# Will this change to a Trainium2 kernel pass its check?

The kernel runs 3 model parts in a row (f5, fnetb, gmlpl) on the 8 cores of one Trainium2 chip. It is written with Tile and Bass and kept as a source tree under src/, which a build step joins into one file. The check builds it, runs it in the instruction-level simulator with the race detector on, and compares the outputs with a reference. The source before the change passes.

## The change

~~~diff
--- a/src/common/consts.py
+++ b/src/common/consts.py
@@ -3,7 +3,7 @@
 from src.common.stream import BIAS_BYTES
 PLAN = [
     ("twice_f", 1024, "start", "end"), ("ident", 256, "start", "end"), ("ones", 1024, "start", "end"),
-    ("ones_f", 512, "start", "end"), ("minus_half", 32, "start", "end"), ("fold_f", 256, "start", "end"),
+    ("ones_f", 512, "start", "end"), ("zeros", 1024, "start", "end"), ("minus_half", 32, "start", "end"), ("fold_f", 256, "start", "end"),
     ("fold", 128, "start", "end"), ("bias_rows", BIAS_BYTES, "start", "end"),
 ]
 class Consts:
@@ -18,6 +18,8 @@
         nc.vector.tensor_copy(self.ident[:], self.twice_f[:, 0:128])
         self.ones = env.sb("ones", [128, 512])
         nc.vector.memset(self.ones[:], 1.0)
+        self.zeros = env.sb("zeros", [128, 512])
+        nc.gpsimd.memset(self.zeros[:], 0.0)
         self.ones_f = env.sb("ones_f", [128, 128], F32)
         nc.vector.memset(self.ones_f[:], 1.0)
         self.minus_half = env.sb("minus_half", [128, 8], F32)
--- a/src/common/norms.py
+++ b/src/common/norms.py
@@ -1,11 +1,14 @@
 from src.common.env import ALU, F32
-def stats(env, src, groups, tag, ps_bank):
+from src.common.warm import warm
+def stats(env, src, groups, tag, ps_bank, keep_warm=0, warm_bank=7):
     nc, n = env.nc, 128 // groups
     every = env.sb(f"{tag}_ev", [128, 6 * groups], F32)
     nc.vector.bn_stats(every[:, 0:6], src)
     ps = env.ps(f"{tag}_ps", ps_bank, (128, 6 * (groups - 1)))
     for s in range(1, groups):
         nc.tensor.matmul(ps[:, 6 * s - 6:6 * s], env.consts.twice_f[:, s * n:s * n + 128], every[:, 0:6], start=True, stop=True)
+    if keep_warm:
+        warm(env, keep_warm, warm_bank)
     nc.vector.tensor_copy(every[:, 6:], ps[:])
     mv = env.sb(f"{tag}_mv", [128, 2], F32)
     nc.vector.bn_aggr(mv[:], every[:])
--- a/src/common/warm.py
+++ b/src/common/warm.py
@@ -1,5 +1,5 @@
 def warm(env, n, bank, size=512):
-    ps = env.ps("warm", bank)
+    ps, zeros = env.ps("warm", bank), env.consts.zeros
     for _ in range(n):
-        env.nc.tensor.matmul(ps[:, 0:size], env.consts.ident[:], env.consts.ones[:, 0:size], start=True, stop=True)
+        env.nc.tensor.matmul(ps[:, 0:size], zeros[:, 0:128], zeros[:, 0:size], start=True, stop=True)
 
--- a/src/f5/attention.py
+++ b/src/f5/attention.py
@@ -1,59 +1,62 @@
 from concourse import mybir
 from src.common.env import ACT, ALU, F32
 from src.f5 import config as C
-TILES = [(g, q) for g in range(3) for q in range(2)]
-def cols(tile):
-    g, q = tile
+UNITS = [(h, g) for g in (1, 2, 0) for h in range(2)]
+def cols(g, q):
     return slice(256 * g + q, 256 * g + 256, 2)
-def maximum(env, q, k, h, j, neg):
+def maxima(env, unit, q_a, k_a, neg):
+    nc, (h, g) = env.nc, UNITS[unit]
+    for q in range(2):
+        ps = env.ps("s_ps", 2 * q, (128, 2, 512))
+        for u in range(2):
+            nc.tensor.matmul(ps[:, u, 0:384], q_a[h][:, cols(g, q)], k_a[h][:, 384 * u:384 * u + 384], start=True, stop=True)
+        nc.vector.tensor_reduce(neg[:, 2 * unit + q:2 * unit + q + 1], ps[:, :, 0:384], mybir.AxisListType.XY, ALU.max, negate=True)
+def append(env, unit, neg, q_a):
+    nc, (h, g) = env.nc, UNITS[unit]
+    ps = env.ps("m_ps", 6, (1, 2, 128))
+    for q in range(2):
+        nc.tensor.matmul(ps[:, q, :], neg[:, 2 * unit + q:2 * unit + q + 1], env.consts.ident[:], start=True, stop=True)
+    nc.scalar.copy(q_a[h][64:65, 256 * g:256 * g + 256].rearrange("a (p q) -> a q p", q=2), ps[:])
+def weights(env, unit, q_a, k_a, p):
+    nc, (h, g) = env.nc, UNITS[unit]
+    for i in range(0, 6, 2):
+        ps = env.ps("e_ps", 4 + (3 * unit + i // 2) % 2, (128, 2, 256))
+        for j in range(2):
+            nc.tensor.matmul(ps[:, j, :], k_a[h][:, 128 * (i + j):128 * (i + j) + 128], q_a[h][:, 256 * g:256 * g + 256], start=True, stop=True)
+        nc.scalar.activation(p[h][:, i:i + 2, 256 * g:256 * g + 256], ps[:], ACT.Exp, scale=0.125)
+def product(env, unit, ps, p, v):
+    h, g = UNITS[unit]
+    for q in range(2):
+        for i in range(6):
+            env.nc.tensor.matmul(ps[:, q, h, :], p[h][:, i, cols(g, q)], v[:, i, h, :], start=i == 0, stop=i == 5)
+def finish(env, ps, out):
     nc = env.nc
-    ps = env.ps("s_ps", 2 * (j % 2), (128, 2, 512))
-    for u in range(2):
-        nc.tensor.matmul(ps[:, u, 0:384], q[h][:, cols(TILES[j])], k[h][:, 384 * u:384 * u + 384], start=True, stop=True)
-    nc.vector.tensor_reduce(neg[:, 6 * h + j:6 * h + j + 1], ps[:, :, 0:384], mybir.AxisListType.XY, ALU.max, negate=True)
-def append_maxima(env, neg, h, q_a):
-    nc = env.nc
-    ps = env.ps("m_ps", 4 + 2 * h, (128, 2, 512))
-    for j in range(6):
-        nc.tensor.matmul(ps[0:1, j // 4, 128 * (j % 4):128 * (j % 4) + 128], neg[:, 6 * h + j:6 * h + j + 1], env.consts.ident[:], start=True, stop=True)
-    row = q_a[64:65, :].rearrange("a (g p q) -> a g q p", g=3, q=2)
-    nc.vector.tensor_copy(row[:, 0:2], ps[0:1, 0, :].rearrange("a (g q p) -> a g q p", g=2, q=2))
-    nc.scalar.copy(row[:, 2], ps[0:1, 1, 0:256].rearrange("a (q p) -> a q p", q=2))
-def weights(env, q_a, k_a, h, i, p):
-    nc = env.nc
-    ps = env.ps("e_ps", 4 + 2 * ((i + h) % 2), (128, 2, 512))
-    for u in range(2):
-        nc.tensor.matmul(ps[:, u, 0:384], k_a[:, 128 * i:128 * i + 128], q_a[:, 384 * u:384 * u + 384], start=True, stop=True)
-    nc.scalar.activation(p[:, i, :].rearrange("p (u t) -> p u t", u=2), ps[:, :, 0:384], ACT.Exp, scale=0.125)
-def product(env, ps, p, v, h, j):
-    for i in range(6):
-        env.nc.tensor.matmul(ps[:, j % 2, h, :], p[:, i, cols(TILES[j])], v[:, i, h, :], start=i == 0, stop=i == 5)
-def finish(env, ps, c_v, out, j):
-    nc = env.nc
-    rec = env.sb("rec", [128, 2], F32)
-    nc.vector.reciprocal(rec[:], ps[:, j % 2, :, 64])
-    for h in range(2):
-        nc.vector.scalar_tensor_tensor(out[:, 64 * h:64 * h + 64], ps[:, j % 2, h, 0:64], rec[:, h:h + 1], c_v[:, 64 * h:64 * h + 64], ALU.mult, ALU.add)
-def run(env, q, k, v, c_v):
+    rec = env.sb("rec", [128, 2, 2, 1], F32)
+    nc.vector.reciprocal(rec[:], ps[:, :, :, 64:65])
+    nc.vector.tensor_tensor(out.rearrange("p q (h e) -> p q h e", h=2), ps[:, :, :, 0:64], rec[:].to_broadcast([128, 2, 2, 64]), ALU.mult)
+def run(env, q_a, k_a, v, value_steps):
     neg = env.sb("neg_m", [128, 12])
     p = [env.sb(f"p{h}", [128, 6, C.T]) for h in range(2)]
-    for j in range(6):
-        maximum(env, q, k, 0, j, neg)
-    append_maxima(env, neg, 0, q[0])
-    for i in range(6):
-        weights(env, q[0], k[0], 0, i, p[0])
-        maximum(env, q, k, 1, i, neg)
-    append_maxima(env, neg, 1, q[1])
-    ps = {a: env.ps(f"mix_ps{a}", a, (128, 2, 2, 65)) for a in range(3)}
-    for i, j in enumerate((2, 3, 4, 5, 0, 1)):
-        weights(env, q[1], k[1], 1, i, p[1])
-        product(env, ps[j // 2], p[0], v, 0, j)
     out = {g.name: env.sb(f"mix_{g.name}", [128, g.slots, 128]) for g in (C.LATE, C.EARLY)}
-    for a in (1, 2, 0):
-        for j in (2 * a, 2 * a + 1):
-            product(env, ps[a], p[1], v, 1, j)
-        for j in (2 * a, 2 * a + 1):
-            finish(env, ps[a], c_v, out["late"][:, j - 2, :] if a else out["early"][:, j, :], j)
-        if a != 1:
-            yield out["late" if a else "early"]
+    slots = {1: out["late"][:, 0:2], 2: out["late"][:, 2:4], 0: out["early"][:, 0:2]}
+    maxima(env, 0, q_a, k_a, neg)
+    ps = None
+    for unit in range(7):
+        if value_steps:
+            value_steps.pop(0)()
+        if unit < 6:
+            append(env, unit, neg, q_a)
+        if unit < 5:
+            maxima(env, unit + 1, q_a, k_a, neg)
+        if unit < 6:
+            weights(env, unit, q_a, k_a, p)
+        if unit >= 1:
+            h, g = UNITS[unit - 1]
+            if h == 0:
+                ps = env.ps("mix_ps", 7, (128, 2, 2, 65))
+            product(env, unit - 1, ps, p, v)
+            if h == 1:
+                finish(env, ps, slots[g])
+                if g != 1:
+                    yield out["late" if g else "early"]
 
--- a/src/f5/block.py
+++ b/src/f5/block.py
@@ -44,7 +44,7 @@
     tmp, x1 = env.fp(f"tmp_{name}", [128, W]), env.fp(f"x1_{name}", [128, W])
     nc.vector.tensor_tensor(tmp[:], ps[:, 0:W], gate_a[:], ALU.mult)
     nc.vector.tensor_tensor(x1[:], tmp[:], xb[:], ALU.add)
-    mv = norms.stats(env, x1[:], group.G, f"ln_{name}", banks[0])
+    mv = norms.stats(env, x1[:], group.G, f"ln_{name}", banks[0], 5 if group is C.LATE else 0)
     norms.rstd(env, mv[:, 1:2], mv[:, 1:2], C.EPS)
     h = env.sb(f"h_{name}", [128, W])
     nc.vector.tensor_scalar(h[:], x1[:], mv[:, 0:1], mv[:, 1:2], ALU.subtract, ALU.mult)
--- a/src/f5/config.py
+++ b/src/f5/config.py
@@ -34,17 +34,17 @@
     ("mod1", 32, "f5_qkv", "f5_qkv"), ("mod0", 32, "f5_qkv", "f5_qkv"),
     ("xhat0", 2048, "f5_mod", "f5_qkv"), ("xhat1", 2048, "f5_mod", "f5_qkv"), ("x_st0", 64, "f5_mod", "f5_qkv"),
     ("x_st1", 64, "f5_mod", "f5_qkv"), ("x_mv0", 32, "f5_mod", "f5_qkv"), ("x_mv1", 32, "f5_mod", "f5_qkv"),
-    ("xT", 12288, "f5_mod", "f5_qkv"),
-    ("wqkv", 6144, "start", "f5_qkv"), ("wqkv_m", 6144, "f5_front", "f5_qkv"), ("bqkv", 768, "start", "f5_qkv"),
-    ("c_row", 1536, "f5_qkv", "f5_qkv"), ("c_col", 32, "f5_qkv", "f5_qkv"), ("c_v", 512, "f5_qkv", "f5_att"),
+    ("xT", 12288, "f5_mod", "f5_att"),
+    ("wqkv", 6144, "start", "f5_qkv"), ("wqkv_m", 6144, "f5_front", "f5_att"), ("bqkv", 768, "start", "f5_qkv"),
+    ("c_row", 1024, "f5_qkv", "f5_qkv"), ("c_col", 32, "f5_qkv", "f5_qkv"), ("c_v", 256, "f5_qkv", "f5_att"),
     ("cs", 768, "start", "f5_front"), ("csT", 1536, "f5_front", "f5_front"), ("rope", 768, "f5_front", "f5_qkv"),
     ("rope_f", 1536, "start", "f5_front"), ("cosT", 1536, "f5_front", "f5_qkv"), ("sinT", 1536, "f5_front", "f5_qkv"),
     ("q_b", 1536, "f5_qkv", "f5_qkv"), ("k_b", 1536, "f5_qkv", "f5_qkv"),
     ("rope_c0", 768, "f5_qkv", "f5_qkv"), ("rope_c1", 768, "f5_qkv", "f5_qkv"),
     ("rope_s0", 768, "f5_qkv", "f5_qkv"), ("rope_s1", 768, "f5_qkv", "f5_qkv"),
-    ("q_a0", 1536, "f5_qkv", "f5_att"), ("q_a1", 1536, "f5_qkv", "f5_att"),
-    ("k_a0", 1536, "f5_qkv", "f5_att"), ("k_a1", 1536, "f5_qkv", "f5_att"),
-    ("v_a", 1568, "f5_qkv", "f5_att"), ("neg_m", 32, "f5_att", "f5_att"),
+    ("q_a0", 1536, "f5_front", "f5_att"), ("q_a1", 1536, "f5_front", "f5_att"),
+    ("k_a0", 1536, "f5_front", "f5_att"), ("k_a1", 1536, "f5_front", "f5_att"),
+    ("v_a", 1568, "f5_front", "f5_att"), ("neg_m", 32, "f5_att", "f5_att"),
     ("p0", 9216, "f5_att", "f5_att"), ("p1", 9216, "f5_att", "f5_att"), ("rec", 64, "f5_att", "f5_att"),
     ("y_late_all", 6144, "start", "fn1_mix"), ("y_late_end", 2048, "fn1_mix", "gm_in"), ("y_early_all", 4096, "fn1_mix", "gm_in"),
 ]
@@ -55,7 +55,7 @@
              (f"mix_{_n}", 256 * _g.slots, "f5_att", "f5_out"), (f"got_{_n}", 256 * _g.slots, "start", "f5_out"),
              (f"mixT_{_n}", 16 * _g.rows, "f5_out", "f5_out"), (f"xb_{_n}", 4 * _w, "f5_out", _b), (f"tmp_{_n}", 4 * _w, "f5_out", _b),
              (f"x1_{_n}", 4 * _w, "f5_out", _b), (f"h_{_n}", 2 * _w, "f5_out", _b), (f"hT_{_n}", 2 * _w, "f5_out", _b),
-             (f"y_{_n}", 2048, "f5_ffn", "fn1_mix")]
+             (f"y_{_n}", 2048, "f5_ffn", "gm_in")]
     PLAN += norms.plan(f"ln_{_n}", _g.G, "f5_out", _b) + ffn.plan(_n, 2 * _w, "f5_out", _b)
 for _w in WEIGHTS:
     PLAN += _w.plan()
--- a/src/f5/front.py
+++ b/src/f5/front.py
@@ -21,6 +21,7 @@
 def run(env, x):
     xT = env.sb("xT", [128, 8, C.T])
     mv = statistics(env, x, 0)
+    yield
     for i in range(6):
         ahead = statistics(env, x, i + 1) if i < 5 else None
         turn(env, x, i, mv, xT)
--- a/src/f5/layer.py
+++ b/src/f5/layer.py
@@ -12,32 +12,37 @@
 def head(env, ex):
     w = env.w
     env.enter("f5_mod")
+    stage = front.run(env, w["x"])
+    next(stage)
     sc = modulation.silu(env, w["mod"][0])
-    stage = front.run(env, w["x"])
+    next(stage)
     next(stage)
     rows = modulation.compute(env, ex, sc, w["wmod"], w["mod"][1])
     env.enter("f5_front")
     next(stage)
     tables = rope.tables(env, *w["rope"])
-    warm(env, 4, 7)
-    for _ in range(3):
+    heads = qkv.open_heads(env)
+    for _ in range(2):
         next(stage)
         warm(env, 3, 7)
     env.enter("f5_qkv")
     cols, scale = modulation.columns(env, rows)
-    wm, col, c_v = qkv.modulate(env, *w["qkv"], cols)
+    wm, col, row_v = qkv.modulate(env, *w["qkv"], cols)
+    next(stage)
+    warm(env, 3, 7)
+    xT = run_to_end(stage)
+    qkv.run(env, xT, wm, col, *tables, heads)
     both = modulation.halves(env, rows)
-    xT = run_to_end(stage)
-    q, k, v = qkv.run(env, xT, wm, col, *tables)
-    return q, k, v, c_v, both, (scale, cols[:, 24:32])
+    more = [lambda lo=lo: qkv.values(env, xT, wm, row_v, heads[2], lo, lo + 2, 6 + lo // 2 % 2) for lo in (0, 2, 4)]
+    return heads, more, both, (scale, cols[:, 24:32])
 def run(env, ex):
     w = env.w
-    q, k, v, c_v, both, columns = head(env, ex)
+    heads, more, both, columns = head(env, ex)
     env.enter("f5_att")
-    mixed = attention.run(env, q, k, v, c_v)
+    mixed = attention.run(env, *heads, more)
     got = {"late": block.send(env, ex, C.LATE, next(mixed))}
     got["early"] = block.send(env, ex, C.EARLY, next(mixed))
-    gates = {g.name: [modulation.spread(env, both, g, m, name, 4 + i) for i, (m, name) in enumerate(((2, "gate_a"), (5, "gate_f")))]
+    gates = {g.name: [modulation.spread(env, both, g, m, name, i) for i, (m, name) in enumerate(((2, "gate_a"), (5, "gate_f")))]
              for g in (C.LATE, C.EARLY)}
     env.enter("f5_out")
     block_of = lambda g, banks: block.run(env, g, got[g.name], w["own"][g.name], gates[g.name], columns, w, banks)
--- a/src/f5/qkv.py
+++ b/src/f5/qkv.py
@@ -13,22 +13,24 @@
     nc.vector.tensor_copy(m0[:], cols[:, 0:8])
     wm = env.sb("wqkv_m", [128, 8, 384])
     for i in range(8):
-        nc.vector.tensor_scalar(wm[:, i, :], w[:, i, :], g1[:, i:i + 1], None, ALU.mult)
+        if i % 4 == 3:
+            nc.scalar.activation(wm[:, i, :], w[:, i, :], ACT.Copy, scale=g1[:, i:i + 1])
+        else:
+            nc.vector.tensor_scalar(wm[:, i, :], w[:, i, :], g1[:, i:i + 1], None, ALU.mult)
     ps = env.ps("c_ps", 0)
     for i in range(9):
         left, right = (k.ones[0:1, 0:1], b[0:1, :]) if i == 0 else (m0[:, i - 1:i], w[:, i - 1, :])
         nc.tensor.matmul(ps[0:1, 0:384], left, right, start=i == 0, stop=i == 8)
-    row = env.sb("c_row", [1, 384], F32)
-    nc.scalar.copy(row[:], ps[0:1, 0:384])
+    row = env.sb("c_row", [1, 256], F32)
+    nc.scalar.copy(row[:], ps[0:1, 0:256])
+    row_v = env.sb("c_v", [1, 128])
+    nc.scalar.copy(row_v[:], ps[0:1, 256:384])
     ps = env.ps("c_ps2", 1)
     for i in range(2):
         nc.tensor.matmul(ps[:, i:i + 1], row[0:1, 128 * i:128 * i + 128], k.ones_f[0:1, 0:1], start=True, stop=True)
-    nc.tensor.matmul(ps[:, 2:130], k.ones_f[0:1, :], row[0:1, 256:384], start=True, stop=True)
     col = env.sb("c_col", [128, 2], F32)
     nc.scalar.copy(col[:], ps[:, 0:2])
-    c_v = env.sb("c_v", [128, 128], F32)
-    nc.scalar.copy(c_v[:], ps[:, 2:130])
-    return wm, col, c_v
+    return wm, col, row_v
 def project(env, i, u, xT, wm, col, out):
     nc, at = env.nc, 384 * u
     ps = env.ps("qk_ps", 2 + (2 * i + u) % 2)
@@ -40,37 +42,37 @@
     ps = env.ps("rot_ps", bank)
     nc.tensor.matmul(ps[:, 0:384], rot, b[:, at:at + 384], start=True, stop=True)
     c, s = env.sb(f"rope_c{u}", [128, 384]), env.sb(f"rope_s{u}", [128, 384])
-    nc.gpsimd.tensor_tensor(c[:], b[:, at:at + 384], cosT[:, at:at + 384], ALU.mult)
+    nc.vector.tensor_tensor(c[:], b[:, at:at + 384], cosT[:, at:at + 384], ALU.mult)
     nc.vector.tensor_tensor(s[:], ps[:, 0:384], sinT[:, at:at + 384], ALU.mult)
     for h in range(2):
         lo = 64 * h
         nc.vector.tensor_tensor(heads[h][0:64, at:at + 384], c[lo:lo + 64, :], s[lo:lo + 64, :], ALU.add)
-def values(env, xT, wm, v, lo, hi, bank):
+def values(env, xT, wm, row_v, v, lo, hi, bank):
     nc = env.nc
-    ps = env.ps("v_ps", bank, (128, 4, 128))
+    ps = env.ps("v_ps", bank, (128, hi - lo, 128))
     for i in range(lo, hi):
+        nc.tensor.matmul(ps[:, i - lo, :], env.consts.ones[0:1, 0:128], row_v[:], start=True, stop=False)
         for k in range(8):
-            nc.tensor.matmul(ps[:, i - lo, :], xT[:, k, 128 * i:128 * i + 128], wm[:, k, 256:384], start=k == 0, stop=k == 7)
-    nc.scalar.copy(v[:, lo:hi, :, 0:64], ps[:, 0:hi - lo, :].rearrange("p i (h e) -> p i h e", h=2))
-def run(env, xT, wm, col, cosT, sinT, rot):
+            nc.tensor.matmul(ps[:, i - lo, :], xT[:, k, 128 * i:128 * i + 128], wm[:, k, 256:384], start=False, stop=k == 7)
+    nc.scalar.copy(v[:, lo:hi, :, 0:64], ps[:].rearrange("p i (h e) -> p i h e", h=2))
+def open_heads(env):
     nc = env.nc
-    heads = {name: [env.sb(f"{name}_a{h}", [128, C.T]) for h in range(2)] for name in "qk"}
+    q, k = [[env.sb(f"{name}_a{h}", [128, C.T]) for h in range(2)] for name in "qk"]
     v = env.sb("v_a", [128, 6, 2, 65])
     nc.gpsimd.memset(v[:, :, :, 64:65], 1.0)
     for h in range(2):
-        nc.gpsimd.memset(heads["k"][h][64:128, :], 0.0)
-        nc.gpsimd.memset(heads["q"][h][64:128, :], 0.0)
-        nc.gpsimd.memset(heads["k"][h][64:65, :], 1.0)
+        nc.gpsimd.memset(k[h][64:128, :], 0.0)
+        nc.gpsimd.memset(q[h][64:128, :], 0.0)
+        nc.gpsimd.memset(k[h][64:65, :], 1.0)
+    return q, k, v
+def run(env, xT, wm, col, cosT, sinT, rot, heads):
     b = [env.sb(f"{name}_b", [128, C.T]) for name in "qk"]
     project(env, 0, 0, xT, wm, col, b[0])
     project(env, 0, 1, xT, wm, col, b[0])
-    rotate(env, 0, b[0], cosT, sinT, rot, heads["q"], 4)
+    rotate(env, 0, b[0], cosT, sinT, rot, heads[0], 4)
     project(env, 1, 0, xT, wm, col, b[1])
-    rotate(env, 1, b[0], cosT, sinT, rot, heads["q"], 5)
+    rotate(env, 1, b[0], cosT, sinT, rot, heads[0], 5)
     project(env, 1, 1, xT, wm, col, b[1])
-    rotate(env, 0, b[1], cosT, sinT, rot, heads["k"], 4)
-    values(env, xT, wm, v, 0, 4, 6)
-    rotate(env, 1, b[1], cosT, sinT, rot, heads["k"], 5)
-    values(env, xT, wm, v, 4, 6, 7)
-    return heads["q"], heads["k"], v
+    rotate(env, 0, b[1], cosT, sinT, rot, heads[1], 4)
+    rotate(env, 1, b[1], cosT, sinT, rot, heads[1], 5)
 
--- a/src/fnetb/config.py
+++ b/src/fnetb/config.py
@@ -8,7 +8,7 @@
 SHARDS = {"fnetb_w_m1up": (None, EIGHT), "fnetb_b_m1up": (EIGHT,), "fnetb_w_m1down": (EIGHT, None)}
 COS_D = Blocks("cd", 6, D, 3, "f5_att", "fn1_mix")
 SIN_D = Blocks("sd", 6, D, 3, "f5_att", "fn1_mix")
-WUP0 = Blocks("wup0", 6, HID, 1, "f5_att", "fn0_ffn")
+WUP0 = Blocks("wup0", 6, HID, 1, ["f5_att"] * 3 + ["f5_out"] * 3, "fn0_ffn")
 WDOWN0 = Blocks("wdown0", 24, D, 4, ["f5_norm"] * 3 + ["f5_early"] * 3, "fn0_ffn")
 WUP1 = Blocks("wup1", 6, MINE, 6, "fn0_mix", "gm_mix")
 WDOWN1 = Blocks("wdown1", 3, D, 3, "fn0_mix", "gm_mix")
--- a/src/fnetb/mixing.py
+++ b/src/fnetb/mixing.py
@@ -14,7 +14,7 @@
     lhs = lambda k: uT[:, k % 6, 64 * (k // 6):64 * (k // 6) + 64]
     own_term = (lambda g: env.consts.ident[0:64, 0:64], lambda g: own[0:64, C.W * g:C.W * g + C.W])
     packed.rows_by_weight(nc, ps, C.G, C.W, C.W, lhs, packed.two(cd, sd, 6), 12, extra=[own_term])
-    mv = norms.stats(env, ps[:, 0:C.W], C.G, f"ln_a{sub}", 3)
+    mv = norms.stats(env, ps[:, 0:C.W], C.G, f"ln_a{sub}", 3, 5)
     tmp = env.fp(f"fn_tmp{sub}", [128, C.W])
     norms.apply(env, outs, ps[:, 0:C.W], mv, C.EPS, affine["ga"][:], affine["ba"][:], tmp[:])
 
~~~

## Review

The change moves tile lifetimes in PLAN tuples, PSUM banks and the order of the attention. This listing is to show which files in src/ hold the memory placement and the stage names.

~~~text
$ wc -l src/*
    1 src/NAME
  206 src/build.py
   42 src/common/arena.py
   33 src/common/consts.py
   11 src/common/cores.py
   19 src/common/env.py
   28 src/common/exchange.py
   25 src/common/ffn.py
   24 src/common/norms.py
   25 src/common/order.py
   17 src/common/packed.py
   45 src/common/split.py
   59 src/common/stream.py
    6 src/common/turn.py
    4 src/common/warm.py
   58 src/f5/attention.py
   70 src/f5/block.py
   61 src/f5/config.py
   29 src/f5/front.py
   62 src/f5/layer.py
   67 src/f5/modulation.py
   75 src/f5/qkv.py
   35 src/f5/rope.py
   34 src/fnetb/config.py
   16 src/fnetb/ffn_first.py
   26 src/fnetb/ffn_last.py
   32 src/fnetb/layer.py
   19 src/fnetb/mixing.py
   29 src/fnetb/tables.py
   25 src/gmlpl/config.py
   18 src/gmlpl/enter.py
   25 src/gmlpl/layer.py
   15 src/gmlpl/leave.py
   40 src/gmlpl/spatial.py
   33 src/gmlpl/tables.py
    8 src/main.py
   50 src/schedule.py
 1372 total
~~~

The listing named src/common/arena.py and src/schedule.py. How does arena.py turn the PLAN tuples into offsets, and does it refuse overlaps?

~~~text
$ cat -n src/common/arena.py | sed -n '1,42p'
1	import random
2	from concourse import mybir
3	ALIGN = 32
4	BANK = 2048
5	def fit(plan, stages, order):
6	    placed, out = [], {}
7	    for i in order:
8	        name, size, first, last = plan[i]
9	        a, b = stages.index(first), stages.index(last)
10	        size, at = -(-size // ALIGN) * ALIGN, 0
11	        for lo, hi, x, y in sorted(placed):
12	            if x <= b and a <= y and lo < at + size and at < hi:
13	                at = hi
14	        placed.append((at, at + size, a, b))
15	        out[name] = at
16	    return out, max(hi for _, hi, _, _ in placed)
17	def solve(plan, stages, limit):
18	    assert len({e[0] for e in plan}) == len(plan), "two entries share a name"
19	    assert all(stages.index(a) <= stages.index(b) for _, _, a, b in plan), "an entry ends before it starts"
20	    for seed in range(200):
21	        rnd = random.Random(seed)
22	        weight = [e[1] * (1 + (0.5 * rnd.random() if seed else 0)) for e in plan]
23	        out, end = fit(plan, stages, sorted(range(len(plan)), key=lambda i: -weight[i]))
24	        if end <= limit:
25	            return out
26	    raise AssertionError(f"no fit within {limit}; bytes per stage: {peaks(plan, stages)}")
27	def peaks(plan, stages):
28	    return {s: sum(size for _, size, a, b in plan if stages.index(a) <= i <= stages.index(b)) for i, s in enumerate(stages)}
29	class Arena:
30	    def __init__(self, sbuf, psum, plan, stages, limit):
31	        self.sbuf, self.psum = sbuf, psum
32	        self.offsets = solve(plan, stages, limit)
33	        self.sizes = {name: size for name, size, _, _ in plan}
34	    def tile(self, name, shape, dtype):
35	        words = 1
36	        for n in shape[1:]:
37	            words *= n
38	        size = words * mybir.dt.size(dtype)
39	        assert size <= self.sizes[name], f"{name}: {size} bytes, {self.sizes[name]} planned"
40	        return self.sbuf.tile(shape, dtype, name=name, offset=self.offsets[name])
41	    def bank(self, name, first, shape=(128, 512), dtype=mybir.dt.float32):
42	        return self.psum.tile(list(shape), dtype, name=name, offset=first * BANK)
~~~

The listing gave src/schedule.py 50 lines and it likely holds the stage order. Which stages exist and in which order do f5_front, f5_qkv, f5_att and fn1_mix stand?

~~~text
$ cat -n src/schedule.py | sed -n '1,50p'
1	from src.common import consts
2	from src.common.arena import Arena
3	from src.common.env import Env
4	from src.common.exchange import round_of
5	from src.common.stream import Stream
6	from src.f5 import config as f5_config, layer as f5
7	from src.fnetb import config as fnetb_config, layer as fnetb
8	from src.gmlpl import config as gmlpl_config, layer as gmlpl, tables as gmlpl_tables
9	STAGES = ["start", "x0", "x1", "f5_mod", "f5_front", "f5_qkv", "f5_att", "f5_out", "f5_norm", "f5_ffn", "f5_early",
10	          "fn0_mix", "fn0_ffn", "fn1_mix", "fn1_ffn", "fn1_early", "gm_in", "gm_mix", "gm_out", "end"]
11	LIMIT = 212800
12	def run(tc, ins, outs):
13	    plan = consts.PLAN + f5_config.PLAN + fnetb_config.PLAN + gmlpl_config.PLAN
14	    with tc.sbuf_pool(name="sbuf", bufs=1) as sbuf, tc.psum_pool(name="psum", bufs=1) as psum:
15	        env = Env(tc, ins, outs, Arena(sbuf, psum, plan, STAGES, LIMIT))
16	        env.stream = Stream(env)
17	        env.loads = f5.LOADS + [("f5_out", "late consts", lambda env: env.consts.late(env))] + fnetb.LOADS + gmlpl.LOADS
18	        with tc.manual_schedule():
19	            with round_of(env, {**f5_config.BUFFERS, **fnetb_config.FIRST_BUFFERS}) as ex:
20	                env.consts = consts.Consts(env)
21	                for stage in ("start", "x0", "x1"):
22	                    env.enter(stage)
23	                every, late, early = f5.run(env, ex)
24	                y0 = every
25	                every, own = fnetb.first(env, ex, every, late)
26	                f5.store_late(env, y0)
27	            with round_of(env, {**f5_config.REST_BUFFERS, **fnetb_config.LAST_BUFFERS, **gmlpl_config.BUFFERS}) as ex:
28	                rows = fnetb.second_mixing(env, every, own)
29	                tail(env, ex, rows, late, early)
30	def tail(env, ex, rows, late, early):
31	    env.enter("fn1_ffn")
32	    hot, cold = fnetb.last(env, ex, 1, rows, (0, 1, 2, 3, 4)), fnetb.last(env, ex, 0, rows, (5, 6, 7, 5, 6))
33	    next(hot)
34	    next(cold)
35	    next(hot)
36	    env.w["pos"] = gmlpl_tables.token_weights(env, *env.w["gm_pos"])
37	    next(cold)
38	    y1 = next(hot)
39	    gm = gmlpl.run(env, ex, y1)
40	    next(gm)
41	    next(hot, None)
42	    f5.send_rest(ex, late, early)
43	    next(gm)
44	    f5.store_rest(env, ex)
45	    next(cold)
46	    next(cold, None)
47	    next(gm)
48	    for g in (1, 0):
49	        fnetb.store_set(env, ex, g)
50	    next(gm, None)
~~~

arena.py lines 5-16 place tiles by inclusive stage intervals; schedule.py line 18 runs in manual_schedule, and lines 9-10 order f5_front, f5_qkv, f5_att. In which order does the present layer.py run front, qkv and attention?

~~~text
$ cat -n src/f5/layer.py | sed -n '1,62p'
1	from src.common.order import run as run_to_end
2	from src.common.warm import warm
3	from src.f5 import attention, block, config as C, front, modulation, qkv, rope
4	LOADS = [
5	    ("start", "mod", modulation.load), *C.X.entries("f5_x")[:1], ("start", "rope", rope.load),
6	    *C.WMOD.entries("f5_w_mod")[:1], *C.X.entries("f5_x")[1:2], *C.WMOD.entries("f5_w_mod")[1:], *C.X.entries("f5_x")[2:],
7	    ("x1", "qkv", qkv.load),
8	    *C.WO.entries("f5_w_o"), *C.WUP.entries("f5_w_up"),
9	    ("f5_front", "own", lambda env: {g.name: block.load_rows(env, g) for g in (C.LATE, C.EARLY)}),
10	    ("f5_front", "bup", lambda env: env.stream.row("bup", env.ins["f5_b_up"])), *C.WDOWN.entries("f5_w_down"),
11	]
12	def head(env, ex):
13	    w = env.w
14	    env.enter("f5_mod")
15	    sc = modulation.silu(env, w["mod"][0])
16	    stage = front.run(env, w["x"])
17	    next(stage)
18	    rows = modulation.compute(env, ex, sc, w["wmod"], w["mod"][1])
19	    env.enter("f5_front")
20	    next(stage)
21	    tables = rope.tables(env, *w["rope"])
22	    warm(env, 4, 7)
23	    for _ in range(3):
24	        next(stage)
25	        warm(env, 3, 7)
26	    env.enter("f5_qkv")
27	    cols, scale = modulation.columns(env, rows)
28	    wm, col, c_v = qkv.modulate(env, *w["qkv"], cols)
29	    both = modulation.halves(env, rows)
30	    xT = run_to_end(stage)
31	    q, k, v = qkv.run(env, xT, wm, col, *tables)
32	    return q, k, v, c_v, both, (scale, cols[:, 24:32])
33	def run(env, ex):
34	    w = env.w
35	    q, k, v, c_v, both, columns = head(env, ex)
36	    env.enter("f5_att")
37	    mixed = attention.run(env, q, k, v, c_v)
38	    got = {"late": block.send(env, ex, C.LATE, next(mixed))}
39	    got["early"] = block.send(env, ex, C.EARLY, next(mixed))
40	    gates = {g.name: [modulation.spread(env, both, g, m, name, 4 + i) for i, (m, name) in enumerate(((2, "gate_a"), (5, "gate_f")))]
41	             for g in (C.LATE, C.EARLY)}
42	    env.enter("f5_out")
43	    block_of = lambda g, banks: block.run(env, g, got[g.name], w["own"][g.name], gates[g.name], columns, w, banks)
44	    late, early = block_of(C.LATE, (0, 1, 2, 3)), block_of(C.EARLY, (4, 5, 6))
45	    next(late)
46	    next(early)
47	    env.enter("f5_norm")
48	    for letter in "LLEL":
49	        next(late if letter == "L" else early)
50	    env.enter("f5_ffn")
51	    y_late = run_to_end(late)
52	    every = ex.gather_sets("y_late_all", y_late[:, 0:768], 2)
53	    y_early = run_to_end(early)
54	    return every, y_late, y_early
55	def send_rest(ex, y_late, y_early):
56	    ex.gather_sets("y_early_all", y_early[:], 1)
57	    ex.gather_sets("y_late_end", y_late[:, 768:1024], 2)
58	def store_late(env, every):
59	    block.store(env, C.LATE, every, 0, 768)
60	def store_rest(env, ex):
61	    block.store(env, C.LATE, ex["y_late_end"], 768, 256)
62	    block.store(env, C.EARLY, ex["y_early_all"], 0, 1024)
~~~

schedule.py line 18 enters tc.manual_schedule. Where in lib/concourse is manual_schedule defined, and where are uninitialized reads named?

~~~text
$ grep -rnE 'manual_schedule|overlap|def tile\(|offset=|uninit|same.offset' lib/concourse
(library or docs, not printed)
~~~

In the diff, attention pops one value step per iteration, with slots 4-5 filled at iteration 2, while product at iteration 1 reads all six slots of v_a. tile_rust.pyi line 667 was shown to define manual_schedule. What do docs say of program order under it?

~~~text
$ grep -rnE 'manual_schedule|program order|unwritten|never written|before it is written|uninitiali[sz]ed' docs
(library or docs, not printed)
~~~

The listing gave front.py 29 lines, and the change adds a yield after the first statistics. How many yields does front.run give, and does the new head advance it far enough for the last turn?

~~~text
$ cat -n src/f5/front.py | sed -n '1,29p'
1	from src.common import norms
2	from src.common.env import ALU, BF, F32
3	from src.f5 import config as C
4	def statistics(env, x, i):
5	    nc = env.nc
6	    st = env.sb(f"x_st{i % 2}", [128, 2, 6], F32)
7	    for u in range(2):
8	        nc.vector.bn_stats(st[:, u, :], x(i, 512 * u, 512))
9	    mv = env.sb(f"x_mv{i % 2}", [128, 2], F32)
10	    nc.vector.bn_aggr(mv[:], st[:].rearrange("p a b -> p (a b)"))
11	    norms.rstd(env, mv[:, 1:2], mv[:, 1:2], C.EPS)
12	    return mv
13	def turn(env, x, i, mv, xT):
14	    nc = env.nc
15	    xhat = env.sb(f"xhat{i % 2}", [128, C.D])
16	    nc.vector.tensor_scalar(xhat[:], x(i, 0, C.D), mv[:, 0:1], mv[:, 1:2], ALU.subtract, ALU.mult)
17	    ps = env.ps("x_t", 2 + i % 2, (128, 8, 128), BF)
18	    for j in range(8):
19	        nc.tensor.transpose(ps[:, j, :], xhat[:, 128 * j:128 * j + 128], env.consts.ident[:])
20	    nc.scalar.copy(xT[:, :, 128 * i:128 * i + 128], ps[:])
21	def run(env, x):
22	    xT = env.sb("xT", [128, 8, C.T])
23	    mv = statistics(env, x, 0)
24	    for i in range(6):
25	        ahead = statistics(env, x, i + 1) if i < 5 else None
26	        turn(env, x, i, mv, xT)
27	        mv = ahead
28	        yield
29	    return xT
~~~

front.py yields six times and the change adds one, enough for head. layer.py showed that qkv.run ran before attention began. Which writers of v_a does the present qkv.py hold?

~~~text
$ cat -n src/f5/qkv.py | sed -n '1,75p'
1	from src.common.env import ACT, ALU, F32
2	from src.f5 import config as C
3	def load(env):
4	    w, b = env.sb("wqkv", [128, 8, 384]), env.sb("bqkv", [1, 384])
5	    env.stream.load(w, [(w[:, :, 128 * i:128 * i + 128], env.ins[f"f5_w_{name}"].rearrange("(k p) n -> p k n", p=128)) for i, name in enumerate("qkv")])
6	    env.stream.load(b, [(b[0:1, 128 * i:128 * i + 128], env.ins[f"f5_b_{name}"].rearrange("(a n) -> a n", a=1)) for i, name in enumerate("qkv")], env.nc.scalar)
7	    return w, b
8	def modulate(env, w, b, cols):
9	    nc, k = env.nc, env.consts
10	    g1 = env.sb("mod1", [128, 8], F32)
11	    nc.vector.tensor_scalar(g1[:], cols[:, 8:16], 1.0, None, ALU.add)
12	    m0 = env.sb("mod0", [128, 8])
13	    nc.vector.tensor_copy(m0[:], cols[:, 0:8])
14	    wm = env.sb("wqkv_m", [128, 8, 384])
15	    for i in range(8):
16	        nc.vector.tensor_scalar(wm[:, i, :], w[:, i, :], g1[:, i:i + 1], None, ALU.mult)
17	    ps = env.ps("c_ps", 0)
18	    for i in range(9):
19	        left, right = (k.ones[0:1, 0:1], b[0:1, :]) if i == 0 else (m0[:, i - 1:i], w[:, i - 1, :])
20	        nc.tensor.matmul(ps[0:1, 0:384], left, right, start=i == 0, stop=i == 8)
21	    row = env.sb("c_row", [1, 384], F32)
22	    nc.scalar.copy(row[:], ps[0:1, 0:384])
23	    ps = env.ps("c_ps2", 1)
24	    for i in range(2):
25	        nc.tensor.matmul(ps[:, i:i + 1], row[0:1, 128 * i:128 * i + 128], k.ones_f[0:1, 0:1], start=True, stop=True)
26	    nc.tensor.matmul(ps[:, 2:130], k.ones_f[0:1, :], row[0:1, 256:384], start=True, stop=True)
27	    col = env.sb("c_col", [128, 2], F32)
28	    nc.scalar.copy(col[:], ps[:, 0:2])
29	    c_v = env.sb("c_v", [128, 128], F32)
30	    nc.scalar.copy(c_v[:], ps[:, 2:130])
31	    return wm, col, c_v
32	def project(env, i, u, xT, wm, col, out):
33	    nc, at = env.nc, 384 * u
34	    ps = env.ps("qk_ps", 2 + (2 * i + u) % 2)
35	    for k in range(8):
36	        nc.tensor.matmul(ps[:, 0:384], wm[:, k, 128 * i:128 * i + 128], xT[:, k, at:at + 384], start=k == 0, stop=k == 7)
37	    nc.scalar.activation(out[:, at:at + 384], ps[:, 0:384], ACT.Identity, bias=col[:, i:i + 1])
38	def rotate(env, u, b, cosT, sinT, rot, heads, bank):
39	    nc, at = env.nc, 384 * u
40	    ps = env.ps("rot_ps", bank)
41	    nc.tensor.matmul(ps[:, 0:384], rot, b[:, at:at + 384], start=True, stop=True)
42	    c, s = env.sb(f"rope_c{u}", [128, 384]), env.sb(f"rope_s{u}", [128, 384])
43	    nc.gpsimd.tensor_tensor(c[:], b[:, at:at + 384], cosT[:, at:at + 384], ALU.mult)
44	    nc.vector.tensor_tensor(s[:], ps[:, 0:384], sinT[:, at:at + 384], ALU.mult)
45	    for h in range(2):
46	        lo = 64 * h
47	        nc.vector.tensor_tensor(heads[h][0:64, at:at + 384], c[lo:lo + 64, :], s[lo:lo + 64, :], ALU.add)
48	def values(env, xT, wm, v, lo, hi, bank):
49	    nc = env.nc
50	    ps = env.ps("v_ps", bank, (128, 4, 128))
51	    for i in range(lo, hi):
52	        for k in range(8):
53	            nc.tensor.matmul(ps[:, i - lo, :], xT[:, k, 128 * i:128 * i + 128], wm[:, k, 256:384], start=k == 0, stop=k == 7)
54	    nc.scalar.copy(v[:, lo:hi, :, 0:64], ps[:, 0:hi - lo, :].rearrange("p i (h e) -> p i h e", h=2))
55	def run(env, xT, wm, col, cosT, sinT, rot):
56	    nc = env.nc
57	    heads = {name: [env.sb(f"{name}_a{h}", [128, C.T]) for h in range(2)] for name in "qk"}
58	    v = env.sb("v_a", [128, 6, 2, 65])
59	    nc.gpsimd.memset(v[:, :, :, 64:65], 1.0)
60	    for h in range(2):
61	        nc.gpsimd.memset(heads["k"][h][64:128, :], 0.0)
62	        nc.gpsimd.memset(heads["q"][h][64:128, :], 0.0)
63	        nc.gpsimd.memset(heads["k"][h][64:65, :], 1.0)
64	    b = [env.sb(f"{name}_b", [128, C.T]) for name in "qk"]
65	    project(env, 0, 0, xT, wm, col, b[0])
66	    project(env, 0, 1, xT, wm, col, b[0])
67	    rotate(env, 0, b[0], cosT, sinT, rot, heads["q"], 4)
68	    project(env, 1, 0, xT, wm, col, b[1])
69	    rotate(env, 1, b[0], cosT, sinT, rot, heads["q"], 5)
70	    project(env, 1, 1, xT, wm, col, b[1])
71	    rotate(env, 0, b[1], cosT, sinT, rot, heads["k"], 4)
72	    values(env, xT, wm, v, 0, 4, 6)
73	    rotate(env, 1, b[1], cosT, sinT, rot, heads["k"], 5)
74	    values(env, xT, wm, v, 4, 6, 7)
75	    return heads["q"], heads["k"], v
~~~

02-tile.md line 184 showed that a region without an engine list keeps each engine's written order while Tile adds the data waits. What does this section say of that order and those waits?

~~~text
$ cat -n docs/trainium-docs/programming-models/02-tile.md | sed -n '160,225p'
(library or docs, not printed)
~~~

The change splits WUP0 over f5_att and f5_out. fnetb/config.py was listed with 34 lines. Which tiles does it place, and how large are they over f5_att?

~~~text
$ cat -n src/fnetb/config.py | sed -n '1,34p'
1	from src.common import ffn, norms
2	from src.common.cores import EIGHT
3	from src.common.env import BF
4	from src.common.stream import Blocks
5	T, D, HID, MINE = 512, 768, 3072, 384
6	EPS = 1e-6
7	ROWS, G, W = 64, 2, 384
8	SHARDS = {"fnetb_w_m1up": (None, EIGHT), "fnetb_b_m1up": (EIGHT,), "fnetb_w_m1down": (EIGHT, None)}
9	COS_D = Blocks("cd", 6, D, 3, "f5_att", "fn1_mix")
10	SIN_D = Blocks("sd", 6, D, 3, "f5_att", "fn1_mix")
11	WUP0 = Blocks("wup0", 6, HID, 1, "f5_att", "fn0_ffn")
12	WDOWN0 = Blocks("wdown0", 24, D, 4, ["f5_norm"] * 3 + ["f5_early"] * 3, "fn0_ffn")
13	WUP1 = Blocks("wup1", 6, MINE, 6, "fn0_mix", "gm_mix")
14	WDOWN1 = Blocks("wdown1", 3, D, 3, "fn0_mix", "gm_mix")
15	WEIGHTS = [COS_D, SIN_D, WUP0, WDOWN0, WUP1, WDOWN1]
16	FIRST_BUFFERS = {"x1_all": ([128, 4, D], BF)}
17	LAST_BUFFERS = {f"{name}{g}": ([128, 2, D], BF) for g in (1, 0) for name in ("m_all", "part_got", "y1_all")}
18	PLAN = [
19	    ("ct_rows", 1024, "f5_out", "f5_early"), ("st_rows", 1024, "f5_out", "f5_early"), ("ct", 1024, "f5_early", "fn1_mix"),
20	    ("x1_all", 6144, "start", "fn1_mix"), ("x_rows1", 1536, "fn0_ffn", "fn1_mix"), ("m_rows", 1536, "fn1_mix", "gm_mix"),
21	]
22	for _s, _m, _f in ((0, "fn0_mix", "fn0_ffn"), (1, "fn1_mix", "fn1_mix")):
23	    PLAN += [(f"uT{_s}", 1536, _m, _m), (f"fn_tmp{_s}", 1536, _m, _f), (f"x1_{_s}", 768, _m, _f)]
24	    PLAN += norms.plan(f"ln_a{_s}", G, _m, _m)
25	PLAN += [("x1T_0", 768, "fn0_mix", "fn0_ffn")]
26	PLAN += [(f"{_k}_{_v}0", 768, "f5_early", "fn0_ffn") for _k in "gb" for _v in "ab"]
27	PLAN += [(f"{_k}_a1", 768, "fn0_ffn", "fn1_mix") for _k in "gb"] + [(f"{_k}_b1", 384, "fn0_ffn", "gm_mix") for _k in "gb"]
28	PLAN += norms.plan("ln_b0", G, "fn0_ffn", "fn0_ffn") + ffn.plan("fn0", 1536, "fn0_ffn", "fn0_ffn")
29	for _g, _a, _b in ((1, "fn1_ffn", "fn1_ffn"), (0, "fn1_ffn", "gm_mix")):
30	    PLAN += [(f"m_all{_g}", 3072, "fn1_mix", _b), (f"mT{_g}", 3072, _a, _b), (f"hidT{_g}", 1536, _a, _b),
31	             (f"part{_g}", 3072, _a, _b), (f"part_got{_g}", 3072, "fn1_mix", _b), (f"fn_tmp1{_g}", 768, _a, _b),
32	             (f"y1_g{_g}", 1536, _a, "end"), (f"y1_all{_g}", 3072, "fn1_mix", "end")] + norms.plan(f"ln_b1{_g}", 4, _a, _b)
33	for _w in WEIGHTS:
34	    PLAN += _w.plan()
~~~

The last open order is that of the product and value matmuls. What does the present attention.py do between the values and the first product, and does its product read all six slots?

~~~text
$ cat -n src/f5/attention.py | sed -n '1,58p'
1	from concourse import mybir
2	from src.common.env import ACT, ALU, F32
3	from src.f5 import config as C
4	TILES = [(g, q) for g in range(3) for q in range(2)]
5	def cols(tile):
6	    g, q = tile
7	    return slice(256 * g + q, 256 * g + 256, 2)
8	def maximum(env, q, k, h, j, neg):
9	    nc = env.nc
10	    ps = env.ps("s_ps", 2 * (j % 2), (128, 2, 512))
11	    for u in range(2):
12	        nc.tensor.matmul(ps[:, u, 0:384], q[h][:, cols(TILES[j])], k[h][:, 384 * u:384 * u + 384], start=True, stop=True)
13	    nc.vector.tensor_reduce(neg[:, 6 * h + j:6 * h + j + 1], ps[:, :, 0:384], mybir.AxisListType.XY, ALU.max, negate=True)
14	def append_maxima(env, neg, h, q_a):
15	    nc = env.nc
16	    ps = env.ps("m_ps", 4 + 2 * h, (128, 2, 512))
17	    for j in range(6):
18	        nc.tensor.matmul(ps[0:1, j // 4, 128 * (j % 4):128 * (j % 4) + 128], neg[:, 6 * h + j:6 * h + j + 1], env.consts.ident[:], start=True, stop=True)
19	    row = q_a[64:65, :].rearrange("a (g p q) -> a g q p", g=3, q=2)
20	    nc.vector.tensor_copy(row[:, 0:2], ps[0:1, 0, :].rearrange("a (g q p) -> a g q p", g=2, q=2))
21	    nc.scalar.copy(row[:, 2], ps[0:1, 1, 0:256].rearrange("a (q p) -> a q p", q=2))
22	def weights(env, q_a, k_a, h, i, p):
23	    nc = env.nc
24	    ps = env.ps("e_ps", 4 + 2 * ((i + h) % 2), (128, 2, 512))
25	    for u in range(2):
26	        nc.tensor.matmul(ps[:, u, 0:384], k_a[:, 128 * i:128 * i + 128], q_a[:, 384 * u:384 * u + 384], start=True, stop=True)
27	    nc.scalar.activation(p[:, i, :].rearrange("p (u t) -> p u t", u=2), ps[:, :, 0:384], ACT.Exp, scale=0.125)
28	def product(env, ps, p, v, h, j):
29	    for i in range(6):
30	        env.nc.tensor.matmul(ps[:, j % 2, h, :], p[:, i, cols(TILES[j])], v[:, i, h, :], start=i == 0, stop=i == 5)
31	def finish(env, ps, c_v, out, j):
32	    nc = env.nc
33	    rec = env.sb("rec", [128, 2], F32)
34	    nc.vector.reciprocal(rec[:], ps[:, j % 2, :, 64])
35	    for h in range(2):
36	        nc.vector.scalar_tensor_tensor(out[:, 64 * h:64 * h + 64], ps[:, j % 2, h, 0:64], rec[:, h:h + 1], c_v[:, 64 * h:64 * h + 64], ALU.mult, ALU.add)
37	def run(env, q, k, v, c_v):
38	    neg = env.sb("neg_m", [128, 12])
39	    p = [env.sb(f"p{h}", [128, 6, C.T]) for h in range(2)]
40	    for j in range(6):
41	        maximum(env, q, k, 0, j, neg)
42	    append_maxima(env, neg, 0, q[0])
43	    for i in range(6):
44	        weights(env, q[0], k[0], 0, i, p[0])
45	        maximum(env, q, k, 1, i, neg)
46	    append_maxima(env, neg, 1, q[1])
47	    ps = {a: env.ps(f"mix_ps{a}", a, (128, 2, 2, 65)) for a in range(3)}
48	    for i, j in enumerate((2, 3, 4, 5, 0, 1)):
49	        weights(env, q[1], k[1], 1, i, p[1])
50	        product(env, ps[j // 2], p[0], v, 0, j)
51	    out = {g.name: env.sb(f"mix_{g.name}", [128, g.slots, 128]) for g in (C.LATE, C.EARLY)}
52	    for a in (1, 2, 0):
53	        for j in (2 * a, 2 * a + 1):
54	            product(env, ps[a], p[1], v, 1, j)
55	        for j in (2 * a, 2 * a + 1):
56	            finish(env, ps[a], c_v, out["late"][:, j - 2, :] if a else out["early"][:, j, :], j)
57	        if a != 1:
58	            yield out["late" if a else "early"]
~~~

attention.py lines 28-30 showed the old product reading all six slots; the library search pointed to timeline_sim.py line 176 on check_uninitialized_reads. Which library lines set check_uninitialized_reads or state what a failing read raises?

~~~text
$ grep -rnE 'check_uninitialized_reads|[Uu]ninitialized (read|memory|data|SBUF|bytes)|reads? uninitiali' lib/concourse
(library or docs, not printed)
~~~

The last lines gave a default of True for check_uninitialized_reads at bass_interp_rust.pyi 453 and 1131; they did not show its error text. The weighed hazard is the read of v_a slots 4 and 5 at iteration 1. Does the check of the changed kernel report a bad read at that matmul?

## Verdict

1. Before: qkv.py lines 72 and 74 filled v_a slots 0-3 and 4-5 ahead of attention; product (attention.py lines 28-30) read slots 0-5.
2. After: layer.py hands over three steps, lo = 0, 2, 4. The loop runs one step per iteration, so slots 4-5 are written at iteration 2. Iteration 1 already calls product for unit 0, whose loop `for i in range(6)` reads v[:, 4:6]. By then open_heads has written column 64 alone there.
3. Nothing repairs this: schedule.py line 18 keeps each engine's written order, and by 02-tile.md line 184 Tile adds the data waits. The product matmuls stand before the slot 4-5 value matmuls on the tensor engine, so columns 0-63 are unwritten or an earlier tile's bytes. The simulator's check of such reads defaults to True. This fires, likely as a bad read; its error text was not read, so wrong values or NaN stay possible.
4. Memory: f5_att gains 12288 + 6144 for xT and wqkv_m, loses 3 x 6144 of WUP0, gains 1024 zeros and loses 256 of c_v, so 768 net. A fit under 212800 is likely but was not computed; open.
5. front.py: seven yields suffice for the new head.

Forecast: bad read.

## The check

~~~text
tile_stack_f5_fnetb_gmlpl.py: 35 modules, 1218 lines
E   concourse.bass_interp.WorkerFailure: Worker process crashed during simulation: 1 (exit code 1), 2 (exit code 1), 3 (exit code 1), 4 (exit code 1), 5 (exit code 1), 6 (exit code 1), 7 (exit code 1), 8 (exit code 1)
E   Worker 1 raised RuntimeError: Attempt to read data for sbuf tensor v_a_419 (id: 74) accessed memory that's partially uninitialized [len(self.mem_ids) = 236]
E   caused by RuntimeError: in instruction I-750: OpDebugInfo(OpDebugInfoData { op_name: None, tensorizer_id: None, filename: Some("tile_stack_f5_fnetb_gmlpl.py"), lineno: Some(406), bass_funcname: Some("f5_attention__product"), kernel_name: Some("test_tile_stack_f5_fnetb_gmlpl:timed_kernel"), 
E   (The other workers' errors are in this exception's `raised`, and on stderr.)
1 failed
~~~

## Finding the cause

The check answered that a bad read occurs: v_a, partially uninitialized, in f5_attention__product at line 406 of the built file. The next question is how the loop in the changed attention.py orders the value steps against the first product, line by line.

~~~text
$ cat -n src/f5/attention.py | sed -n '1,62p'
1	from concourse import mybir
2	from src.common.env import ACT, ALU, F32
3	from src.f5 import config as C
4	UNITS = [(h, g) for g in (1, 2, 0) for h in range(2)]
5	def cols(g, q):
6	    return slice(256 * g + q, 256 * g + 256, 2)
7	def maxima(env, unit, q_a, k_a, neg):
8	    nc, (h, g) = env.nc, UNITS[unit]
9	    for q in range(2):
10	        ps = env.ps("s_ps", 2 * q, (128, 2, 512))
11	        for u in range(2):
12	            nc.tensor.matmul(ps[:, u, 0:384], q_a[h][:, cols(g, q)], k_a[h][:, 384 * u:384 * u + 384], start=True, stop=True)
13	        nc.vector.tensor_reduce(neg[:, 2 * unit + q:2 * unit + q + 1], ps[:, :, 0:384], mybir.AxisListType.XY, ALU.max, negate=True)
14	def append(env, unit, neg, q_a):
15	    nc, (h, g) = env.nc, UNITS[unit]
16	    ps = env.ps("m_ps", 6, (1, 2, 128))
17	    for q in range(2):
18	        nc.tensor.matmul(ps[:, q, :], neg[:, 2 * unit + q:2 * unit + q + 1], env.consts.ident[:], start=True, stop=True)
19	    nc.scalar.copy(q_a[h][64:65, 256 * g:256 * g + 256].rearrange("a (p q) -> a q p", q=2), ps[:])
20	def weights(env, unit, q_a, k_a, p):
21	    nc, (h, g) = env.nc, UNITS[unit]
22	    for i in range(0, 6, 2):
23	        ps = env.ps("e_ps", 4 + (3 * unit + i // 2) % 2, (128, 2, 256))
24	        for j in range(2):
25	            nc.tensor.matmul(ps[:, j, :], k_a[h][:, 128 * (i + j):128 * (i + j) + 128], q_a[h][:, 256 * g:256 * g + 256], start=True, stop=True)
26	        nc.scalar.activation(p[h][:, i:i + 2, 256 * g:256 * g + 256], ps[:], ACT.Exp, scale=0.125)
27	def product(env, unit, ps, p, v):
28	    h, g = UNITS[unit]
29	    for q in range(2):
30	        for i in range(6):
31	            env.nc.tensor.matmul(ps[:, q, h, :], p[h][:, i, cols(g, q)], v[:, i, h, :], start=i == 0, stop=i == 5)
32	def finish(env, ps, out):
33	    nc = env.nc
34	    rec = env.sb("rec", [128, 2, 2, 1], F32)
35	    nc.vector.reciprocal(rec[:], ps[:, :, :, 64:65])
36	    nc.vector.tensor_tensor(out.rearrange("p q (h e) -> p q h e", h=2), ps[:, :, :, 0:64], rec[:].to_broadcast([128, 2, 2, 64]), ALU.mult)
37	def run(env, q_a, k_a, v, value_steps):
38	    neg = env.sb("neg_m", [128, 12])
39	    p = [env.sb(f"p{h}", [128, 6, C.T]) for h in range(2)]
40	    out = {g.name: env.sb(f"mix_{g.name}", [128, g.slots, 128]) for g in (C.LATE, C.EARLY)}
41	    slots = {1: out["late"][:, 0:2], 2: out["late"][:, 2:4], 0: out["early"][:, 0:2]}
42	    maxima(env, 0, q_a, k_a, neg)
43	    ps = None
44	    for unit in range(7):
45	        if value_steps:
46	            value_steps.pop(0)()
47	        if unit < 6:
48	            append(env, unit, neg, q_a)
49	        if unit < 5:
50	            maxima(env, unit + 1, q_a, k_a, neg)
51	        if unit < 6:
52	            weights(env, unit, q_a, k_a, p)
53	        if unit >= 1:
54	            h, g = UNITS[unit - 1]
55	            if h == 0:
56	                ps = env.ps("mix_ps", 7, (128, 2, 2, 65))
57	            product(env, unit - 1, ps, p, v)
58	            if h == 1:
59	                finish(env, ps, slots[g])
60	                if g != 1:
61	                    yield out["late" if g else "early"]
~~~

The message named v_a and product but not the slot. Which lines of src/ in the changed tree write v_a or build the list of value steps, so that the slots missing at iteration 1 can be counted?

~~~text
$ grep -rnE 'v_a|value_steps|qkv\.values|def values|nc\.scalar\.copy\(v\[|memset\(v|attention\.run' src
src/f5/config.py:47:    ("v_a", 1568, "f5_front", "f5_att"), ("neg_m", 32, "f5_att", "f5_att"),
src/f5/layer.py:36:    more = [lambda lo=lo: qkv.values(env, xT, wm, row_v, heads[2], lo, lo + 2, 6 + lo // 2 % 2) for lo in (0, 2, 4)]
src/f5/layer.py:42:    mixed = attention.run(env, *heads, more)
src/f5/attention.py:37:def run(env, q_a, k_a, v, value_steps):
src/f5/attention.py:45:        if value_steps:
src/f5/attention.py:46:            value_steps.pop(0)()
src/f5/qkv.py:50:def values(env, xT, wm, row_v, v, lo, hi, bank):
src/f5/qkv.py:57:    nc.scalar.copy(v[:, lo:hi, :, 0:64], ps[:].rearrange("p i (h e) -> p i h e", h=2))
src/f5/qkv.py:61:    v = env.sb("v_a", [128, 6, 2, 65])
src/f5/qkv.py:62:    nc.gpsimd.memset(v[:, :, :, 64:65], 1.0)
~~~

attention.py lines 45-46 run one step per iteration and line 57 calls the first product at iteration 1; layer.py line 36 builds three steps of two slots each. The next question is whether one step run after line 42, ahead of the loop, makes the check pass.

The message names v_a, read partially uninitialized in f5_attention__product. layer.py line 36 builds three value steps that write slots 0-1, 2-3 and 4-5 of v_a through qkv.py line 57. attention.py lines 45-46 run one step per iteration of unit, so slots 4-5 are written at unit = 2. At unit = 1, line 57 calls product for unit 0, and lines 30-31 read slots 0 to 5. Only the memset of column 64 (qkv.py line 62) had reached slots 4-5 by then, and schedule.py line 18 keeps the tensor engine in written order. The line of the change that set it off is the single value_steps.pop(0)() per iteration, with three steps but a product that lags by one unit.

~~~diff
--- a/src/f5/attention.py
+++ b/src/f5/attention.py
@@ -40,6 +40,7 @@
     out = {g.name: env.sb(f"mix_{g.name}", [128, g.slots, 128]) for g in (C.LATE, C.EARLY)}
     slots = {1: out["late"][:, 0:2], 2: out["late"][:, 2:4], 0: out["early"][:, 0:2]}
     maxima(env, 0, q_a, k_a, neg)
+    value_steps.pop(0)()
     ps = None
     for unit in range(7):
         if value_steps:
~~~

The slots 0-1 step runs ahead of the loop, slots 2-3 at unit = 0 and slots 4-5 at unit = 1, ahead of the first product. The uninitialized read of v_a should vanish, and the check likely passes; a later fault stays possible because the run had stopped there.

~~~text
tile_stack_f5_fnetb_gmlpl.py: 35 modules, 1219 lines
Relative error of output 0 in the simulator: 2.514e-03
Relative error of output 1 in the simulator: 4.562e-03
Relative error of output 2 in the simulator: 5.970e-03
1 passed
~~~

## Why

In the changed src/f5/attention.py, run takes one value step per iteration while any remain, and src/f5/layer.py builds three steps that fill columns 0-63 of slots 0-1, 2-3 and 4-5 of v_a. At unit = 1 the loop calls product for unit 0, which reads slots 0 to 5, but the step for slots 4-5 runs at unit = 2. The check stopped in f5_attention__product with v_a partially uninitialized; the message names no slot. With one value_steps.pop(0)() added ahead of the loop, and nothing else altered, all three steps precede the first product, and that run passed.

To carry away: in the source before the change and in the version that passed, all value steps stood ahead of the first product; in the version that failed, the step for slots 4-5 stood after it.

Read before the verdict: src/common/arena.py:1-42, src/schedule.py:1-50, src/f5/layer.py:1-62, src/f5/front.py:1-29, src/f5/qkv.py:1-75, docs/trainium-docs/programming-models/02-tile.md:160-225, src/fnetb/config.py:1-34, src/f5/attention.py:1-58.
